# Will this change to a Trainium2 kernel pass its check?

The kernel runs 3 model parts in a row (gpt2xl, stablelm, starcoder3) on the 8 cores of one Trainium2 chip. It is written with Tile and Bass and kept as a source tree under src/, which a build step joins into one file. The check builds it, runs it in the instruction-level simulator with the race detector on, and compares the outputs with a reference. The source before the change passes.

## The change

~~~diff
--- a/src/common/norms.py
+++ b/src/common/norms.py
@@ -60,7 +60,7 @@
         nc.scalar.activation(parts[0], x, ACT.Copy)
         nc.vector.tensor_tensor(parts[1], x, parts[0], ALU.subtract)
         yield
-    total = arena.bank("acc", [128, n], F32)
+    total = arena.bank("odd", [128, n], F32)
     mm.accumulate(cx, total, [(ones[:r, :], part[:r, k, :]) for part in parts for k, r in tiles])
     mean = arena.tile(names + "_mean", [128, n], F32)
     nc.vector.tensor_scalar(mean, total, 1.0 / width, None, ALU.mult)
@@ -69,7 +69,7 @@
     square = arena.tile(names + "_sq", [128, kx, n], BF16)
     nc.scalar.activation(square, c, ACT.Square)
     yield
-    var = arena.bank("acc", [128, n], F32)
+    var = arena.bank("odd", [128, n], F32)
     mm.accumulate(cx, var, [(ones[:r, :], square[:r, k, :]) for k, r in tiles])
     nc.vector.tensor_scalar(mean, var, 1.0 / width, eps, ALU.mult, ALU.add)
     rstd = arena.tile(names + "_rstd", [128, n], F32)
--- a/src/gpt2xl/attention.py
+++ b/src/gpt2xl/attention.py
@@ -22,7 +22,7 @@
     turned = cx.arena.bank("tr", [128, u.j + 1, 128], BF16)
     for b in range(u.j + 1):
         mm.transpose(cx, turned[:, b, :], u.p[:, 128 * b : 128 * b + 128])
-    u.pt = cx.arena.tile("pt", [128, u.j + 1, 128], BF16, u.at % 3)
+    u.pt = cx.arena.tile("pt", [128, u.j + 1, 128], BF16, u.at % 2)
     evac.copy(cx, u.pt, turned)
 def values(cx, st, u):
     if u.h == 0:
--- a/src/gpt2xl/head24.py
+++ b/src/gpt2xl/head24.py
@@ -8,8 +8,10 @@
     cx.nc.gpsimd.memset(st.q24[64:128], 0.0)
     st.k24 = cx.arena.tile("k24", [128, 768], BF16)
     cx.nc.gpsimd.memset(st.k24[64:128], 0.0)
-    st.keys24 = cx.arena.tile("keys24", [96, 768], F32)
-    cx.nc.gpsimd.iota(st.keys24, [[16, 8], [128, 6], [1, 16]], base=0, channel_multiplier=0, allow_small_or_imprecise_dtypes=True)
+    keys = cx.arena.tile("keys24", [96, 768], F32)
+    cx.nc.gpsimd.iota(keys, [[16, 8], [128, 6], [1, 16]], base=0, channel_multiplier=0, allow_small_or_imprecise_dtypes=True)
+    st.mask24 = cx.arena.tile("mask24", [96, 768], BF16)
+    cx.nc.vector.tensor_scalar(st.mask24, keys, st.tok24, MASKED, ALU.is_gt, ALU.mult)
 def project(cx, st):
     w = st.w24
     acc = cx.arena.bank("acc", [96, 2, 64], F32)
@@ -20,8 +22,6 @@
     acc = cx.arena.bank("acc", [64, 96], F32)
     mm.accumulate(cx, acc, [(w[k][:, 0, :], st.hTo[:, k, :]) for k, _ in KP])
     qkv.scaled(cx, st.q24[0:64], acc, cx.vec("q24")[0:64])
-    st.mask24 = cx.arena.tile("mask24", [96, 768], BF16)
-    cx.nc.vector.tensor_scalar(st.mask24, st.keys24, st.tok24, MASKED, ALU.is_gt, ALU.mult)
     yield
 def attend(cx, st):
     nc, ident, kv = cx.nc, cx.consts.ident, cx.ex.boxes["kv24"]
--- a/src/gpt2xl/ln1.py
+++ b/src/gpt2xl/ln1.py
@@ -8,7 +8,7 @@
             t = st.x[j] = cx.arena.tile("xo", [96, D], BF16)
             cx.stream.load(t, [(t[OWN * i : OWN * i + OWN], x[cx.own(128 * i, OWN, OWN), :]) for i in range(TILES)], queues)
         else:
-            t = st.x[j] = cx.arena.tile("x", [128, D], BF16, j)
+            t = st.x[j] = cx.arena.tile("x", [128, D], BF16, j % 5)
             cx.stream.load(t, [(t, x[128 * j : 128 * j + 128, :])], queues)
 def start(cx, st):
     st.hT = cx.arena.tile("hT", [128, 13, 768], BF16)
@@ -22,7 +22,7 @@
     st.stats |= {j: (box[:, j, 0:1], box[:, j, 1:2]) for j in range(TILES)}
 def normalize(cx, st, js):
     for j in js:
-        n = st.n[j] = cx.arena.tile("no" if j == "own" else "n", list(st.x[j].shape), BF16, 0 if j == "own" else j % 4)
+        n = st.n[j] = cx.arena.tile("no" if j == "own" else "n", list(st.x[j].shape), BF16, 0 if j == "own" else j % 3)
         norms.normalize(cx, n, st.x[j], *st.stats[j], act=j in (1, 3, 5))
         yield
 def columns(cx, st, js, ring):
--- a/src/gpt2xl/oproj.py
+++ b/src/gpt2xl/oproj.py
@@ -17,7 +17,7 @@
         mm.transpose(cx, turned[:, k, :], rows[:, 128 * k : 128 * k + 128])
     evac.copy(cx, st.mixT[:, 0:12, own], turned)
     yield
-    y = cx.arena.bank("acc" if n == 32 else "wide", [128, 13, n], F32)
+    y = cx.arena.bank("odd" if n == 32 else "wide", [128, 13, n], F32)
     for m, first, width in KT:
         mm.accumulate(cx, y[:width, m, :], [(st.wo[k][:, first : first + width], st.mixT[:, k, own]) for k, _ in KP])
         if m % 3 == 2:
--- a/src/gpt2xl/plan.py
+++ b/src/gpt2xl/plan.py
@@ -3,29 +3,29 @@
 from src.common.context import BF16, F32
 from src.common.stream import Weights
 from src.gpt2xl.config import CHUNKS, D, FF_LOCAL, FF_OWN, LAST_HEAD, QKV, own_span, span
-LN2_PHASES = {"A": ("attn", "attn"), "B": ("ob", "mlpA")}
+LN2_PHASES = {"A": ("qkv", "qkv"), "B": ("ob", "dn")}
 REGIONS = [
-    Region("x", 3200, "ln1", "qkv", 6), Region("n", 3200, "ln1", "qkv", 4), Region("xo", 3200, "ln1", "qkv"), Region("no", 3200, "ln1", "qkv"),
+    Region("x", 3200, "ln1", "qkv", 5), Region("n", 3200, "ln1", "qkv", 3), Region("xo", 3200, "ln1", "qkv"), Region("no", 3200, "ln1", "qkv"),
     Region("hT", 19968, "ln1", "qkv"), Region("hTo", 2496, "ln1", "qkv"), Region("xbT", 4992, "ln1", "ob"),
     Region("w3", 14976, "ln1", "qkv"), Region("w2", 3328, "ln1", "qkv"), Region("w24", 4992, "ln1", "qkv"), Region("wo", 41600, "ln1", "ob"),
-    Region("wup", 19968, "ln1", "mlpB"), Region("wupL", 6656, "ln1", "mlpA"),
+    Region("wup", 19968, "ln1", "mlpB"), Region("wupL", 6656, "ln1", "dn"),
     Region("wdn", 19200, "attn", "l3c"), Region("wdnL", 6400, "attn", "l3c"),
     Region("qk", 1536, "ln1", "attn", 5), Region("v", 2304, "ln1", "attn"),
-    Region("p", 1536, "qkv", "attn", 3), Region("pt", 1536, "qkv", "attn", 3), Region("mixr", 384, "qkv", "attn", 2),
+    Region("p", 1536, "qkv", "attn", 3), Region("pt", 1536, "qkv", "attn", 2), Region("mixr", 384, "qkv", "attn", 2),
     Region("small", 32, "ln1", "l3c", 9),
-    Region("p24", 1536, "attn", "attn"), Region("pt24", 1536, "attn", "attn"),
+    Region("p24", 1536, "qkv", "qkv"), Region("pt24", 1536, "qkv", "qkv"),
     Region("kvr", 256, "qkv", "attn"), Region("q24", 192, "ln1", "attn"), Region("k24", 1536, "ln1", "attn"),
-    Region("mask24", 1536, "qkv", "attn"), Region("keys24", 3072, "ln1", "qkv"), Region("tok24", 4, "ln1", "qkv"),
-    Region("mixT", 2496, "ln1", "ob"), Region("h2o", 2496, "attn", "mlpA"),
-    Region("hidA", 3072, "mlpA", "mlpA"), Region("hidB", 6144, "mlpB", "l3c"), Region("hidL", 384, "attn", "l3c"),
-    Region("part", 4096, "mlpA", "l3c", 2), Region("xd", 4992, "attn", "l3c"),
-    Region("y0T", 2496, "mlpA", "l3c"), Region("y0r", 3200, "mlpA", "l3c"), Region("y0rB", 3200, "l3b", "l3c", 2),
+    Region("mask24", 1536, "ln1", "qkv"), Region("keys24", 3072, "ln1", "ln1"), Region("tok24", 4, "ln1", "ln1"),
+    Region("mixT", 2496, "ln1", "ob"), Region("h2o", 2496, "qkv", "dn"),
+    Region("hidA", 3072, "attn", "dn"), Region("hidB", 6144, "mlpB", "l3c"), Region("hidL", 384, "qkv", "l3c"),
+    Region("part", 4096, "dn", "l3c", 2), Region("xd", 4992, "qkv", "l3c"),
+    Region("y0T", 2496, "dn", "l3c"), Region("y0r", 3200, "dn", "l3c"), Region("y0rB", 3200, "l3b", "l3c", 2),
     Region("bv", 384, "ln1", "qkv"), Region("bkv", 256, "ln1", "qkv"),
     *(Region("ln2" + c + s, n * own_span(c)[1] * 13, *LN2_PHASES[c]) for c in CHUNKS for s, n in (("_x", 4), ("_t", 4), ("_sq", 2))),
     *(Region("ln2" + c + s, 4 * own_span(c)[1], *LN2_PHASES[c]) for c in CHUNKS for s in ("_mean", "_rstd", "_bits")),
 ]
-BOXES = {"stats1": ([128, 6, 2], "ln1", "qkv", F32), "kv24": ([96, 8, 128], "ln1", "attn"), "mix": ([128, 8, QKV], "ln1", "ob"), "h2A": ([128, 8, 13, 32], "ln1", "mlpA")}
-MIDDLE_BOXES = {"stats2": ([128, 2, 2], "ob", "l2n", F32), "h2B": ([128, 8, 13, 64], "ob", "mlpB"), **{f"part{j}": ([128, D], "ob", "mlpA") for j in (0, 1)},
+BOXES = {"stats1": ([128, 6, 2], "ln1", "qkv", F32), "kv24": ([96, 8, 128], "ln1", "attn"), "mix": ([128, 8, QKV], "ln1", "ob"), "h2A": ([128, 8, 13, 32], "ln1", "attn")}
+MIDDLE_BOXES = {"stats2": ([128, 2, 2], "ob", "l2n", F32), "h2B": ([128, 8, 13, 64], "ob", "mlpB"), **{f"part{j}": ([128, D], "ob", "dn") for j in (0, 1)},
                 "y0_0": ([128, D], "ob", "l3a"), "y0_1": ([128, D], "ob", "l2n")}
 LATE_BOXES = {f"part{j}": ([128, D], "l3a", "l3c") for j in range(2, 6)}
 PUSHES, MIDDLE_PUSHES, LATE_PUSHES = 1 + 1 + 6 + 1, 1 + 2 + 2 + 1, 8
--- a/src/schedule.py
+++ b/src/schedule.py
@@ -11,7 +11,7 @@
 from src.stablelm import down as down2, gate_up, norm as norm2, output as output2, plan as plan2
 from src.stablelm.config import D as D2
 from src.starcoder3 import cache, mix, norm as norm3, oproj as oproj3, plan as plan3, qkv as qkv3, scores
-PHASES = ["ln1", "qkv", "attn", "ob", "mlpA", "mlpB", "l2n", "l2a", "l2b", "l3a", "l3b", "l3c"]
+PHASES = ["ln1", "qkv", "attn", "ob", "dn", "mlpB", "l2n", "l2a", "l2b", "l3a", "l3b", "l3c"]
 RINGS = {"acc": [(0, 1), (1, 1)], "tr": [(2, 1)], "mix": [(3, 1)], "wide": [(4, 2), (6, 2)], "half": [(4, 1), (6, 1)],
          "quad": [(4, 1), (5, 1), (6, 1), (7, 1)], "odd": [(5, 1), (7, 1)], "triple": [(4, 3)], "pair": [(0, 2)]}
 BOXES2 = plan2.BOXES | plan3.EARLY_BOXES
@@ -56,11 +56,12 @@
         gathered1 = nc.dram_tensor("y1_gathered", [2, 128, D2], BF16)
         cx.ex.open(tiles(cx, plan.MIDDLE_BOXES), plan.MIDDLE_PUSHES)
         st.y0 = {j: cx.ex.boxes[f"y0_{j}"] if j < 2 else gathered[j - 2] for j in range(6)}
+        st.y0T = cx.arena.tile("y0T", [128, 13, 96], BF16)
+        run_stages(oproj.chunk(cx, st, "B"))
+        weave(chain(mlp_down.tile(cx, st, "A", 0), mlp_down.tile(cx, st, "A", 1)), ln2.chunk(cx, st, "B"))
+        run_stages(mlp_up.local(cx, st, "B"), mlp_down.finish(cx, st, "A", (0, 1)))
         plan2.down_loads(cx, st2)
-        weave(mlp_up.chunk(cx, st, "A"), (ln2.chunk(cx, st, "B"), 2))
-        st.y0T = cx.arena.tile("y0T", [128, 13, 96], BF16)
-        run_stages(mlp_down.tile(cx, st, "A", 0), mlp_down.tile(cx, st, "A", 1), mlp_up.local(cx, st, "B"))
-        weave(mlp_up.chunk(cx, st, "B"), mlp_down.finish(cx, st, "A", (0, 1)))
+        run_stages(mlp_up.chunk(cx, st, "B"))
         plan3.query_loads(cx, st3, after=st.y0[1])
         plan3.value_loads(cx, st3)
         cx.ex.open(tiles(cx, BOXES2), plan2.PUSHES + plan3.EARLY_PUSHES)
@@ -78,29 +79,27 @@
     ln1.statistics(cx, st)
     cx.vec.turn(cx, vectors[0])
     run_stages(ln1.normalize(cx, st, a), ln1.columns(cx, st, a, "quad"), qkv.third_head(cx, st))
-    weave(qkv.chunk(cx, st, a), (chain(ln1.normalize(cx, st, b), ln1.columns(cx, st, b, "odd")), 2))
-    second = chain(ln1.normalize(cx, st, c), ln1.columns(cx, st, c, "odd"), ln1.normalize(cx, st, ("own",)), ln1.columns(cx, st, "own", "odd"))
+    weave(qkv.chunk(cx, st, a), (chain(ln1.normalize(cx, st, ("own", *b)), ln1.columns(cx, st, "own", "odd"), ln1.columns(cx, st, b, "odd")), 2))
+    second = chain(head24.project(cx, st), ln1.normalize(cx, st, c), ln1.columns(cx, st, c, "odd"), ln1.residual(cx, st))
     weave(qkv.chunk(cx, st, b), (attention.tiles(cx, st, a), 2), (second, 2))
-    weave(qkv.chunk(cx, st, c), chain(head24.project(cx, st), ln1.residual(cx, st)), (attention.tiles(cx, st, b), 2))
-    plan.down_loads(cx, st)
-    plan2.gate_up_loads(cx, st2, (0, 1, 2, 3))
-    plan3.key_value_loads(cx, st3)
     for v in vectors[1:]:
         cx.vec.turn(cx, v)
     ln2.start(cx, st)
     mlp_up.start(cx, st)
-    weave(attention.tiles(cx, st, c), chain(head24.attend(cx, st), oproj.chunk(cx, st, "A")))
-    norm = ln2.chunk(cx, st, "A")
-    steps(norm, 3)
-    weave(norm, oproj.chunk(cx, st, "B"))
+    to_norm = chain(head24.attend(cx, st), oproj.chunk(cx, st, "A"), ln2.chunk(cx, st, "A"))
+    weave(qkv.chunk(cx, st, c), (attention.tiles(cx, st, b), 2), (to_norm, 2))
+    plan.down_loads(cx, st)
+    plan2.gate_up_loads(cx, st2, (0, 1, 2, 3))
+    plan3.key_value_loads(cx, st3)
     run_stages(mlp_up.local(cx, st, "A"))
+    weave(mlp_up.chunk(cx, st, "A"), (attention.tiles(cx, st, c), 2))
 def third_layer(cx, st, st2, st3):
     weave(norm3.run(cx, st3, st.y0[0]), mlp_down.tile(cx, st, "B", 2))
     run_stages(qkv3.run(cx, st3))
-    weave(norm3.residual(cx, st3), mlp_down.tile(cx, st, "B", 3))
-    weave(chain(scores.queries(cx, st3), scores.new_keys(cx, st3), scores.run(cx, st3)), mlp_down.tile(cx, st, "B", 4))
-    weave(mix.run(cx, st3), mlp_down.tile(cx, st, "B", 5))
-    run_stages(mlp_down.finish(cx, st, "B", (2, 3)), output2.run(cx, st2, st.rows["A"]), mlp_down.finish(cx, st, "B", (4, 5)))
+    run_stages(norm3.residual(cx, st3), output2.run(cx, st2, st.rows["A"]), mlp_down.tile(cx, st, "B", 3))
+    weave(chain(scores.queries(cx, st3), scores.new_keys(cx, st3), scores.run(cx, st3)), chain(mlp_down.tile(cx, st, "B", 4), mlp_down.tile(cx, st, "B", 5)))
+    weave(mix.run(cx, st3), mlp_down.finish(cx, st, "B", (2, 3)))
+    run_stages(mlp_down.finish(cx, st, "B", (4, 5)))
     run_stages(mix.columns(cx, st3), oproj3.run(cx, st3))
 def tiles(cx, boxes):
     return {n: cx.arena.tile("box_" + n, s, *(t or [BF16])) for n, (s, _, _, *t) in boxes.items()}
--- a/src/stablelm/plan.py
+++ b/src/stablelm/plan.py
@@ -5,7 +5,7 @@
 EIGHT = ("core_a", "core_b", "hbm")
 SHARDS = {"stablelm_w_gate": (None, EIGHT), "stablelm_w_up": (None, EIGHT), "stablelm_w_down": (EIGHT, None)}
 REGIONS = [
-    Region("wgu", 16 * WIDTH * 2, "attn", "l2a"), Region("wdn2", 6 * D * 2, "mlpA", "l2b"),
+    Region("wgu", 16 * WIDTH * 2, "attn", "l2a"), Region("wdn2", 6 * D * 2, "mlpB", "l2b"),
     Region("n2", 3200, "l2n", "l2n", 2), Region("h2T", 16 * 192 * 2, "l2n", "l2a"),
     Region("silu", 768, "l2a", "l2a", 2), Region("hid2", 6 * 256 * 2, "l2a", "l2b"),
     Region("y1T", 1024, "l3b", "l3c"), Region("y1r", 4096, "l3b", "l3c"),
~~~

## Review

The change moves phases, banks and the order of stages. This first read asks how src/schedule.py orders the stages before the change.

~~~text
$ cat -n src/schedule.py | sed -n '1,80p'
1	from contextlib import ExitStack
2	from types import SimpleNamespace
3	from src.common.arena import Arena, Region, dtype_bytes
4	from src.common.consts import Consts, Vectors
5	from src.common.context import BF16, Context
6	from src.common.exchange import Exchange
7	from src.common.stream import Stream
8	from src.common.weave import by_hand, chain, run as run_stages, steps, weave
9	from src.gpt2xl import attention, head24, ln1, ln2, mlp_down, mlp_up, oproj, plan, qkv
10	from src.gpt2xl.config import D, STEPS
11	from src.stablelm import down as down2, gate_up, norm as norm2, output as output2, plan as plan2
12	from src.stablelm.config import D as D2
13	from src.starcoder3 import cache, mix, norm as norm3, oproj as oproj3, plan as plan3, qkv as qkv3, scores
14	PHASES = ["ln1", "qkv", "attn", "ob", "mlpA", "mlpB", "l2n", "l2a", "l2b", "l3a", "l3b", "l3c"]
15	RINGS = {"acc": [(0, 1), (1, 1)], "tr": [(2, 1)], "mix": [(3, 1)], "wide": [(4, 2), (6, 2)], "half": [(4, 1), (6, 1)],
16	         "quad": [(4, 1), (5, 1), (6, 1), (7, 1)], "odd": [(5, 1), (7, 1)], "triple": [(4, 3)], "pair": [(0, 2)]}
17	BOXES2 = plan2.BOXES | plan3.EARLY_BOXES
18	BOXES3 = plan.LATE_BOXES | plan3.BOXES
19	ALL_BOXES = plan.BOXES | plan.MIDDLE_BOXES | BOXES2 | BOXES3
20	COMMON = [
21	    Region("ones", 256, "ln1", "l3c"), Region("ident", 256, "ln1", "l3c"), Region("causal", 256, "ln1", "attn"),
22	    Region("stack16", 32, "ln1", "l3c"), Region("stack8", 32, "ln1", "l3c"), *(Region(f"vec{i}", 256, "ln1", "l3c") for i in range(4)), *(Region(f"vec{i}_rows", 128, "ln1", "qkv") for i in range(4)),
23	    *(Region("ln_" + n, b, "ln1", "mlpB", 4) for n, b in (("stats", 128), ("mv", 8), ("bits", 4), ("var", 4), ("low", 4))),
24	]
25	def run(tc, ins, outs):
26	    cx = Context(tc, ins, outs)
27	    cx.core, cx.parts, cx.lows = tc.nc.partition_id(), 0, 0
28	    with ExitStack() as stack:
29	        boxes = [Region("box_" + n, shape_bytes(s, *t), a, b) for n, (s, a, b, *t) in ALL_BOXES.items()]
30	        cx.arena = Arena(tc, stack, COMMON + plan.REGIONS + plan2.REGIONS + plan3.REGIONS + boxes, PHASES, RINGS)
31	        cx.stream = Stream(cx)
32	        layers(cx)
33	def layers(cx):
34	    nc = cx.nc
35	    st, st2, st3 = SimpleNamespace(x={}, x2={}, hid={}, sums={}, mix={}, rows={}), SimpleNamespace(wgu=[], parts=[]), SimpleNamespace()
36	    ln1.load(cx, st, ("own",), ("sync", "scalar"))
37	    ln1.load(cx, st, (0, 1))
38	    cx.consts, cx.vec = Consts(cx), Vectors()
39	    vectors = [cx.vec.load(cx, "vec0", plan.early_vectors(cx), "scalar")]
40	    plan.small_loads(cx, st)
41	    plan.qkv_loads(cx, st)
42	    ln1.load(cx, st, (2, 3, 4, 5))
43	    plan.last_head_loads(cx, st)
44	    plan.o_loads(cx, st)
45	    plan.up_loads(cx, st)
46	    vectors += [cx.vec.load(cx, f"vec{i + 1}", v(cx), "sync") for i, v in enumerate((plan.late_vectors, plan2.vectors, plan3.vectors))]
47	    ln1.start(cx, st)
48	    cx.ex = Exchange(cx)
49	    cx.ex.open(tiles(cx, plan.BOXES), plan.PUSHES)
50	    qkv.start(cx, st)
51	    oproj.start(cx, st)
52	    head24.start(cx, st)
53	    with by_hand(cx):
54	        first_half(cx, st, st2, st3, vectors)
55	        gathered = nc.dram_tensor("y0_gathered", [4, 128, D], BF16)
56	        gathered1 = nc.dram_tensor("y1_gathered", [2, 128, D2], BF16)
57	        cx.ex.open(tiles(cx, plan.MIDDLE_BOXES), plan.MIDDLE_PUSHES)
58	        st.y0 = {j: cx.ex.boxes[f"y0_{j}"] if j < 2 else gathered[j - 2] for j in range(6)}
59	        plan2.down_loads(cx, st2)
60	        weave(mlp_up.chunk(cx, st, "A"), (ln2.chunk(cx, st, "B"), 2))
61	        st.y0T = cx.arena.tile("y0T", [128, 13, 96], BF16)
62	        run_stages(mlp_down.tile(cx, st, "A", 0), mlp_down.tile(cx, st, "A", 1), mlp_up.local(cx, st, "B"))
63	        weave(mlp_up.chunk(cx, st, "B"), mlp_down.finish(cx, st, "A", (0, 1)))
64	        plan3.query_loads(cx, st3, after=st.y0[1])
65	        plan3.value_loads(cx, st3)
66	        cx.ex.open(tiles(cx, BOXES2), plan2.PUSHES + plan3.EARLY_PUSHES)
67	        run_stages(norm2.run(cx, st2, st.y0), gate_up.run(cx, st2))
68	        plan3.key_loads(cx, st3)
69	        qkv3.rotation(cx, st3)
70	        cache.start(cx, st3)
71	        run_stages(down2.run(cx, st2, ("spec16", "spec8")), cache.run(cx, st3))
72	        plan3.o_loads(cx, st3, after=cx.ex.boxes["spec8"])
73	        cx.ex.open(tiles(cx, BOXES3) | {"y0_rest": gathered[:], "y1_gathered": gathered1[:]}, plan.LATE_PUSHES + plan2.LATE_PUSHES + plan3.PUSHES)
74	        third_layer(cx, st, st2, st3)
75	    cx.ex.close()
76	def first_half(cx, st, st2, st3, vectors):
77	    a, b, c = STEPS
78	    ln1.statistics(cx, st)
79	    cx.vec.turn(cx, vectors[0])
80	    run_stages(ln1.normalize(cx, st, a), ln1.columns(cx, st, a, "quad"), qkv.third_head(cx, st))
~~~

The lines gave the old order: middle boxes opened after first_half, then mlp_up. The next question is how the arena places regions by phase and handles slots and PSUM rings in src/common/arena.py.

~~~text
$ cat -n src/common/arena.py | sed -n '1,80p'
1	import random
2	from dataclasses import dataclass
3	PARTITION_BYTES = 212_480
4	BANK_BYTES = 2048
5	@dataclass(frozen=True)
6	class Region:
7	    name: str
8	    bytes: int
9	    first: str
10	    last: str
11	    slots: int = 1
12	    @property
13	    def span(self):
14	        return -(-self.bytes // 32) * 32 * self.slots
15	def place(regions, live, rank):
16	    placed, offsets, top = [], {}, 0
17	    for r in sorted(regions, key=rank):
18	        a, b = live[r.name]
19	        at = 0
20	        for lo, hi, first, last in placed:
21	            if first <= b and a <= last and lo < at + r.span:
22	                at = max(at, hi)
23	        offsets[r.name] = at
24	        top = max(top, at + r.span)
25	        placed.append((at, at + r.span, a, b))
26	        placed.sort()
27	    return offsets, top
28	def fit(regions, phases, tries=400):
29	    live = {r.name: (phases.index(r.first), phases.index(r.last)) for r in regions}
30	    best = None
31	    for seed in range(tries):
32	        shake = random.Random(seed)
33	        weight = {r.name: r.span * (1 + (seed > 0) * shake.uniform(-0.6, 0.6)) for r in regions}
34	        offsets, top = place(regions, live, lambda r: (-weight[r.name], r.name))
35	        if best is None or top < best[1]:
36	            best = offsets, top
37	        if top <= PARTITION_BYTES:
38	            return best
39	    raise AssertionError(f"SBUF plan needs {best[1]} bytes per partition")
40	class Arena:
41	    def __init__(self, tc, stack, regions, phases, rings):
42	        self.regions = {r.name: r for r in regions}
43	        self.offsets, self.top = fit(regions, phases)
44	        self.sbuf = stack.enter_context(tc.sbuf_pool(name="arena", bufs=1))
45	        self.psum = stack.enter_context(tc.psum_pool(name="banks", bufs=1))
46	        self.rings, self.turn, self.made = rings, dict.fromkeys(rings, 0), 0
47	    def tile(self, name, shape, dtype, slot=0, at=0):
48	        r = self.regions[name]
49	        size = dtype_bytes(dtype)
50	        for n in shape[1:]:
51	            size *= n
52	        assert at + size <= r.bytes and slot < r.slots, (name, shape, at + size, r.bytes)
53	        self.made += 1
54	        where = self.offsets[name] + slot * (r.span // r.slots) + at
55	        return self.sbuf.tile(list(shape), dtype, offset=where, name=f"{name}_{self.made}", tag=f"{name}_{self.made}")
56	    def bank(self, ring, shape, dtype):
57	        runs = self.rings[ring]
58	        first, count = runs[self.turn[ring] % len(runs)]
59	        self.turn[ring] += 1
60	        size = dtype_bytes(dtype)
61	        for n in shape[1:]:
62	            size *= n
63	        assert size <= count * BANK_BYTES, (ring, shape)
64	        self.made += 1
65	        return self.psum.tile(list(shape), dtype, offset=first * BANK_BYTES, name=f"{ring}_{self.made}", tag=f"{ring}_{self.made}")
66	def dtype_bytes(dtype):
67	    return 4 if "32" in str(dtype) else 2
~~~

Arena offsets come from the sizes and the phase spans of the regions, so a tile used outside its declared phases may share bytes; bank rings turn per ring while banks overlap between rings. This read asks what attention.py uses.

~~~text
$ cat -n src/gpt2xl/attention.py | sed -n '1,80p'
1	from src.common import evac, mm, softmax
2	from src.common.context import ALU, BF16, F32
3	from src.gpt2xl import qkv
4	from src.gpt2xl.config import HEAD, HEADS_OWN, OWN, QKV, mix_place
5	class Unit:
6	    def __init__(self, j, h, at):
7	        self.j, self.h, self.at, self.n = j, h, at, 128 * (j + 1)
8	def scores(cx, st, u):
9	    q, k = qkv.head(st, u.h)
10	    rows = slice(128 * u.j, 128 * u.j + 128)
11	    u.s = cx.arena.bank("wide" if u.n > 512 else "half", [128, u.n], F32)
12	    for lo in range(0, u.n, 512):
13	        hi = min(lo + 512, u.n)
14	        cx.nc.tensor.matmul(u.s[:, lo:hi], q[:, rows], k[:, lo:hi], start=True, stop=True)
15	    cx.nc.tensor.matmul(u.s[:, u.n - 128 :], cx.consts.ident, cx.consts.causal, start=False, stop=True, skip_group_check=True)
16	    if u.h == 0:
17	        st.sums[u.j] = cx.arena.tile("small", [128, HEADS_OWN], F32, u.j % 2)
18	    u.p = cx.arena.tile("p", [128, u.n], BF16, u.at % 3)
19	    low = cx.arena.tile("small", [128, 1], F32, 2 + u.at % 3)
20	    softmax.exponentials(cx, u.p, st.sums[u.j][:, u.h : u.h + 1], u.s, 1.0, low)
21	def turn(cx, st, u):
22	    turned = cx.arena.bank("tr", [128, u.j + 1, 128], BF16)
23	    for b in range(u.j + 1):
24	        mm.transpose(cx, turned[:, b, :], u.p[:, 128 * b : 128 * b + 128])
25	    u.pt = cx.arena.tile("pt", [128, u.j + 1, 128], BF16, u.at % 3)
26	    evac.copy(cx, u.pt, turned)
27	def values(cx, st, u):
28	    if u.h == 0:
29	        st.mix[u.j] = cx.arena.bank("mix", [128, HEADS_OWN, HEAD], F32)
30	    cols = slice(HEAD * u.h, HEAD * u.h + HEAD)
31	    mm.accumulate(cx, st.mix[u.j][:, u.h, :], [(u.pt[:, b, :], st.v[:, b, cols]) for b in range(u.j + 1)])
32	    if u.h == HEADS_OWN - 1:
33	        inv = cx.arena.tile("small", [128, HEADS_OWN], F32, 5 + u.j % 2)
34	        cx.nc.vector.reciprocal(inv, st.sums[u.j])
35	        out = cx.arena.tile("mixr", [128, HEADS_OWN, HEAD], BF16, u.j % 2)
36	        cx.nc.vector.tensor_tensor(out, st.mix[u.j], inv.unsqueeze(2).to_broadcast([128, HEADS_OWN, HEAD]), ALU.mult)
37	        box = cx.ex.boxes["mix"][mix_place(u.j) : mix_place(u.j) + OWN]
38	        cx.ex.scatter_side(box, out.rearrange("p h e -> p (h e)"))
39	def tiles(cx, st, js):
40	    units = [Unit(j, h, HEADS_OWN * j + h) for j in js for h in range(HEADS_OWN)]
41	    for i in range(len(units) + 3):
42	        if i < len(units):
43	            scores(cx, st, units[i])
44	        if 2 <= i < len(units) + 2:
45	            turn(cx, st, units[i - 2])
46	        if i >= 3:
47	            values(cx, st, units[i - 3])
48	        yield
~~~

The schedule lines showed ln1 stages reordered by the change. This read asks which slots of x and n ln1.py holds, and until which stage each is read.

~~~text
$ cat -n src/gpt2xl/ln1.py | sed -n '1,70p'
1	from src.common import evac, mm, norms
2	from src.common.context import BF16, F32
3	from src.gpt2xl.config import D, EPS, KT, OWN, PIECES, ROW_CHUNKS, TILES
4	def load(cx, st, tiles, queues=("sync",)):
5	    x = cx.ins["gpt2xl_x"]
6	    for j in tiles:
7	        if j == "own":
8	            t = st.x[j] = cx.arena.tile("xo", [96, D], BF16)
9	            cx.stream.load(t, [(t[OWN * i : OWN * i + OWN], x[cx.own(128 * i, OWN, OWN), :]) for i in range(TILES)], queues)
10	        else:
11	            t = st.x[j] = cx.arena.tile("x", [128, D], BF16, j)
12	            cx.stream.load(t, [(t, x[128 * j : 128 * j + 128, :])], queues)
13	def start(cx, st):
14	    st.hT = cx.arena.tile("hT", [128, 13, 768], BF16)
15	    st.hTo = cx.arena.tile("hTo", [128, 13, 96], BF16)
16	    for t in (st.hT, st.hTo):
17	        cx.nc.gpsimd.memset(t[64:128, 12], 0.0)
18	    st.n, st.stats = {}, {}
19	def statistics(cx, st):
20	    box = cx.ex.boxes["stats1"]
21	    st.stats["own"] = norms.share_row_stats(cx, st.x["own"], ROW_CHUNKS, EPS, box, 0)
22	    st.stats |= {j: (box[:, j, 0:1], box[:, j, 1:2]) for j in range(TILES)}
23	def normalize(cx, st, js):
24	    for j in js:
25	        n = st.n[j] = cx.arena.tile("no" if j == "own" else "n", list(st.x[j].shape), BF16, 0 if j == "own" else j % 4)
26	        norms.normalize(cx, n, st.x[j], *st.stats[j], act=j in (1, 3, 5))
27	        yield
28	def columns(cx, st, js, ring):
29	    gain, bias = (lambda k: cx.vec("g_a", k)), (lambda k: cx.vec("b_a", k))
30	    if js == "own":
31	        yield from norms.rows_to_columns(cx, st.hTo, [(st.n["own"], 0)], PIECES, gain, bias, ring)
32	    else:
33	        first = 128 * js[0]
34	        tiles = [(st.n[j], 128 * j - first) for j in js]
35	        yield from norms.rows_to_columns(cx, st.hT[:, :, first : first + 128 * len(js)], tiles, PIECES, gain, bias, ring)
36	def residual(cx, st):
37	    st.xbT = cx.arena.tile("xbT", [128, 13, 96], F32)
38	    for g in (0, 7):
39	        turned = cx.arena.bank("acc", [128, 7, 96], BF16)
40	        for k, first, rows in KT[g : g + 7]:
41	            mm.transpose(cx, turned[:rows, k - g, :], st.x["own"][:, first : first + rows])
42	        for k, first, rows in KT[g : g + 7]:
43	            evac.shift(cx, st.xbT[:rows, k, :], turned[:rows, k - g, :], cx.vec("b_o", k)[:rows], act=g == 0)
44	        yield
~~~

The change keeps qkv.chunk woven three times with other stages. This read asks which banks and tiles src/gpt2xl/qkv.py takes and how its steps are cut by yields.

~~~text
$ cat -n src/gpt2xl/qkv.py | sed -n '1,80p'
1	from src.common import evac, mm
2	from src.common.context import ALU, BF16, F32
3	from src.gpt2xl.config import KP, QKV
4	def start(cx, st):
5	    nc = cx.nc
6	    st.q01, st.q2, *st.k = (cx.arena.tile("qk", [128, 768], BF16, i) for i in range(5))
7	    for t, rows in ((st.q2, slice(64, 128)), (st.k[0], slice(64, 128)), (st.k[1], slice(0, 64)), (st.k[2], slice(64, 128))):
8	        nc.gpsimd.memset(t[rows], 0.0)
9	    st.v = cx.arena.tile("v", [128, 6, QKV], BF16)
10	    st.w2 = cx.arena.tile("w2", [128, 13, 128], BF16)
11	def third_head(cx, st):
12	    for lo, w in zip((0, 6), st.w3.tiles):
13	        n = w.shape[1]
14	        cx.nc.vector.tensor_copy(st.w2[:, lo : lo + n].rearrange("p k (i e) -> p k i e", i=2), w[:, :, 0:2, 128:192])
15	    yield
16	def scaled(cx, out, in_, bias):
17	    cx.nc.vector.tensor_scalar(out, in_, bias, 0.125, ALU.add, ALU.mult)
18	def chunk(cx, st, js):
19	    first, count = 128 * js[0], 128 * len(js)
20	    cols, w, v = slice(first, first + count), st.w3, cx.vec
21	    lhs = {"q01": lambda k: w[k][:, 0, 0:128], "k01": lambda k: w[k][:, 1, 0:128], "q2": lambda k: st.w2[:, k, :]}
22	    for m, at in lhs.items():
23	        acc = cx.arena.bank("acc", [128, count], F32)
24	        mm.accumulate(cx, acc, [(at(k), st.hT[:, k, cols]) for k, _ in KP])
25	        if m == "q01":
26	            scaled(cx, st.q01[:, cols], acc, v("q01"))
27	        elif m == "k01":
28	            for h, rows in enumerate((slice(0, 64), slice(64, 128))):
29	                evac.shift(cx, st.k[h][rows, cols], acc[rows], v("k01")[rows], act=True)
30	        else:
31	            scaled(cx, st.q2[0:64, cols], acc[0:64], v("q2")[0:64])
32	            evac.shift(cx, st.k[2][0:64, cols], acc[64:128], v("q2")[64:128], act=True)
33	        yield
34	    for j in js:
35	        acc = cx.arena.bank("acc", [128, QKV], F32)
36	        mm.accumulate(cx, acc, [(st.hT[:, k, 128 * j : 128 * j + 128], w[k][:, 2, :]) for k, _ in KP])
37	        cx.nc.vector.tensor_tensor(st.v[:, j, :], acc, st.bv, ALU.add)
38	        yield
39	def head(st, h):
40	    return (st.q2 if h == 2 else st.q01), st.k[h]
~~~

The change moves the output projection for chunk A to the odd ring, next to attention. This read asks what oproj.py reads, writes and holds across its yields.

~~~text
$ cat -n src/gpt2xl/oproj.py | sed -n '1,60p'
1	from src.common import evac, mm
2	from src.common.context import ALU, BF16, F32
3	from src.gpt2xl.config import KP, KT, mix_place, own_span
4	def start(cx, st):
5	    st.mixT = cx.arena.tile("mixT", [128, 13, 96], BF16)
6	    cx.nc.gpsimd.memset(st.mixT[64:128, 12, :], 0.0)
7	def split_rows(op, *aps):
8	    op(*(a[:, 0:12] for a in aps))
9	    op(*(a[0:64, 12:13] for a in aps))
10	def chunk(cx, st, name):
11	    nc, (o, n) = cx.nc, own_span(name)
12	    own = slice(o, o + n)
13	    base = mix_place(o // 16)
14	    rows = cx.ex.boxes["mix"][base : base + n].rearrange("p r c -> p (r c)")
15	    turned = cx.arena.bank("tr", [128, 12, n], BF16)
16	    for k in range(12):
17	        mm.transpose(cx, turned[:, k, :], rows[:, 128 * k : 128 * k + 128])
18	    evac.copy(cx, st.mixT[:, 0:12, own], turned)
19	    yield
20	    y = cx.arena.bank("acc" if n == 32 else "wide", [128, 13, n], F32)
21	    for m, first, width in KT:
22	        mm.accumulate(cx, y[:width, m, :], [(st.wo[k][:, first : first + width], st.mixT[:, k, own]) for k, _ in KP])
23	        if m % 3 == 2:
24	            yield
25	    x = st.x2[name] = cx.arena.tile("ln2" + name + "_x", [128, 13, n], F32)
26	    nc.vector.memset(x[64:128, 12:13, :], 0.0)
27	    split_rows(lambda a, b, c: nc.vector.tensor_tensor(a, b, c, ALU.add), x, y, st.xbT[:, :, own])
28	    yield
~~~

The arena lines showed that the plan's phases decide sharing. This read asks for the full region and box tables and the load functions of the gpt2xl plan.

~~~text
$ cat -n src/gpt2xl/plan.py | sed -n '1,80p'
1	import numpy as np
2	from src.common.arena import Region
3	from src.common.context import BF16, F32
4	from src.common.stream import Weights
5	from src.gpt2xl.config import CHUNKS, D, FF_LOCAL, FF_OWN, LAST_HEAD, QKV, own_span, span
6	LN2_PHASES = {"A": ("attn", "attn"), "B": ("ob", "mlpA")}
7	REGIONS = [
8	    Region("x", 3200, "ln1", "qkv", 6), Region("n", 3200, "ln1", "qkv", 4), Region("xo", 3200, "ln1", "qkv"), Region("no", 3200, "ln1", "qkv"),
9	    Region("hT", 19968, "ln1", "qkv"), Region("hTo", 2496, "ln1", "qkv"), Region("xbT", 4992, "ln1", "ob"),
10	    Region("w3", 14976, "ln1", "qkv"), Region("w2", 3328, "ln1", "qkv"), Region("w24", 4992, "ln1", "qkv"), Region("wo", 41600, "ln1", "ob"),
11	    Region("wup", 19968, "ln1", "mlpB"), Region("wupL", 6656, "ln1", "mlpA"),
12	    Region("wdn", 19200, "attn", "l3c"), Region("wdnL", 6400, "attn", "l3c"),
13	    Region("qk", 1536, "ln1", "attn", 5), Region("v", 2304, "ln1", "attn"),
14	    Region("p", 1536, "qkv", "attn", 3), Region("pt", 1536, "qkv", "attn", 3), Region("mixr", 384, "qkv", "attn", 2),
15	    Region("small", 32, "ln1", "l3c", 9),
16	    Region("p24", 1536, "attn", "attn"), Region("pt24", 1536, "attn", "attn"),
17	    Region("kvr", 256, "qkv", "attn"), Region("q24", 192, "ln1", "attn"), Region("k24", 1536, "ln1", "attn"),
18	    Region("mask24", 1536, "qkv", "attn"), Region("keys24", 3072, "ln1", "qkv"), Region("tok24", 4, "ln1", "qkv"),
19	    Region("mixT", 2496, "ln1", "ob"), Region("h2o", 2496, "attn", "mlpA"),
20	    Region("hidA", 3072, "mlpA", "mlpA"), Region("hidB", 6144, "mlpB", "l3c"), Region("hidL", 384, "attn", "l3c"),
21	    Region("part", 4096, "mlpA", "l3c", 2), Region("xd", 4992, "attn", "l3c"),
22	    Region("y0T", 2496, "mlpA", "l3c"), Region("y0r", 3200, "mlpA", "l3c"), Region("y0rB", 3200, "l3b", "l3c", 2),
23	    Region("bv", 384, "ln1", "qkv"), Region("bkv", 256, "ln1", "qkv"),
24	    *(Region("ln2" + c + s, n * own_span(c)[1] * 13, *LN2_PHASES[c]) for c in CHUNKS for s, n in (("_x", 4), ("_t", 4), ("_sq", 2))),
25	    *(Region("ln2" + c + s, 4 * own_span(c)[1], *LN2_PHASES[c]) for c in CHUNKS for s in ("_mean", "_rstd", "_bits")),
26	]
27	BOXES = {"stats1": ([128, 6, 2], "ln1", "qkv", F32), "kv24": ([96, 8, 128], "ln1", "attn"), "mix": ([128, 8, QKV], "ln1", "ob"), "h2A": ([128, 8, 13, 32], "ln1", "mlpA")}
28	MIDDLE_BOXES = {"stats2": ([128, 2, 2], "ob", "l2n", F32), "h2B": ([128, 8, 13, 64], "ob", "mlpB"), **{f"part{j}": ([128, D], "ob", "mlpA") for j in (0, 1)},
29	                "y0_0": ([128, D], "ob", "l3a"), "y0_1": ([128, D], "ob", "l2n")}
30	LATE_BOXES = {f"part{j}": ([128, D], "l3a", "l3c") for j in range(2, 6)}
31	PUSHES, MIDDLE_PUSHES, LATE_PUSHES = 1 + 1 + 6 + 1, 1 + 2 + 2 + 1, 8
32	def early_vectors(cx):
33	    v = {k[7:]: a for k, a in cx.ins.items() if k.startswith("gpt2xl_")}
34	    q, k = v["b_q"], v["b_k"]
35	    return [("g_a", [(0, 0, v["g_a"])]), ("b_a", [(0, 0, v["b_a"])]), ("q01", [(0, 0, q[cx.own(0, QKV, 128)])]), ("k01", [(0, 0, k[cx.own(0, QKV, 128)])]),
36	            ("q2", [(0, 0, q[cx.own(128, QKV, 64)]), (1, 0, k[cx.own(128, QKV, 64)])]), ("q24", [(0, 0, q[LAST_HEAD:])]), ("b_o", [(0, 0, v["b_o"])])]
37	def late_vectors(cx):
38	    v = {k[7:]: a for k, a in cx.ins.items() if k.startswith("gpt2xl_")}
39	    return [*((n, [(0, 0, v[n])]) for n in ("g_m", "b_m", "b_down")), ("b_up", [(0, 0, v["b_up"][cx.own(0, FF_OWN, FF_OWN)])]),
40	            ("b_upL", [(0, 0, v["b_up"][8 * FF_OWN :])])]
41	def small_loads(cx, st):
42	    ins, load = cx.ins, cx.stream.load
43	    st.bv = cx.arena.tile("bv", [128, QKV], BF16)
44	    load(st.bv, [(st.bv, ins["gpt2xl_b_v"][cx.own(0, QKV, QKV)].partition_broadcast(128))], ("scalar",))
45	    st.bkv = cx.arena.tile("bkv", [96, 2, 64], BF16)
46	    load(st.bkv, [(st.bkv[:, i], ins["gpt2xl_" + n][LAST_HEAD:].partition_broadcast(96)) for i, n in enumerate(("b_k", "b_v"))], ("scalar",))
47	    numbers = np.array([[128 * j + 16 * c + a for j in range(6) for a in range(16)] for c in range(8)], np.float32)
48	    table = cx.nc.inline_tensor(numbers, "own_tokens")
49	    st.tok24 = cx.arena.tile("tok24", [96, 1], F32)
50	    load(st.tok24, [(st.tok24, table[cx.own(0, 1, 1), :].rearrange("o p -> p o"))], ("scalar",))
51	def qkv_loads(cx, st):
52	    names, ins = ("w_q", "w_k", "w_v"), cx.ins
53	    st.w3 = Weights(cx, "w3", [3, QKV], [((i,), ins["gpt2xl_" + n][:, cx.own(0, QKV, QKV)]) for i, n in enumerate(names)], D, (6,))
54	def last_head_loads(cx, st):
55	    names, ins = ("w_q", "w_k", "w_v"), cx.ins
56	    st.w24 = Weights(cx, "w24", [3, 64], [((i,), ins["gpt2xl_" + n][:, LAST_HEAD:]) for i, n in enumerate(names)], D)
57	def o_loads(cx, st):
58	    st.wo = Weights(cx, "wo", [D], [((), cx.ins["gpt2xl_w_o"])], D, (3, 6, 9))
59	def up_loads(cx, st):
60	    up = cx.ins["gpt2xl_w_up"]
61	    st.wup = Weights(cx, "wup", [FF_OWN], [((), up[:, cx.own(0, FF_OWN, FF_OWN)])], D, (6,))
62	    st.wupL = Weights(cx, "wupL", [FF_LOCAL], [((), up[:, 8 * FF_OWN :])], D)
63	def down_loads(cx, st):
64	    down = cx.ins["gpt2xl_w_down"]
65	    st.wdn = Weights(cx, "wdn", [D], [((), down[cx.own(0, FF_OWN, FF_OWN), :])], FF_OWN, (3,))
66	    st.wdnL = Weights(cx, "wdnL", [D], [((), down[8 * FF_OWN :, :])], FF_LOCAL)
~~~

The schedule and plan files name chunks and steps by constants. This read asks for STEPS, CHUNKS and spans in src/gpt2xl/config.py.

~~~text
$ cat -n src/gpt2xl/config.py | sed -n '1,60p'
1	from src.common.context import ktiles
2	TOKENS, D, HEAD, FF = 768, 1600, 64, 6400
3	HEADS_OWN, OWN = 3, 16
4	QKV = HEADS_OWN * HEAD
5	LAST_HEAD = 24 * HEAD
6	FF_OWN, FF_LOCAL = 768, 256
7	TILES = TOKENS // 128
8	STEPS = ((0, 1), (2, 3), (4, 5))
9	CHUNKS = {"A": (0, 1), "B": (2, 3, 4, 5)}
10	EPS = 1e-5
11	KT = ktiles(D)
12	KP = [(k, 128) for k in range(13)]
13	ROW_CHUNKS = [(400 * i, 400 * i + 400) for i in range(4)]
14	PIECES = [[(first, rows, 0)] for _, first, rows in KT]
15	DOWN_CUT = 400
16	def span(chunk):
17	    js = CHUNKS[chunk]
18	    return 128 * js[0], 128 * len(js)
19	def own_span(chunk):
20	    js = CHUNKS[chunk]
21	    return OWN * js[0], OWN * len(js)
22	def mix_place(j):
23	    return OWN * j if j < 2 else 64 + OWN * (j - 2)
~~~

With j % 5, x[5] takes the slot of x[0] at src/gpt2xl/ln1.py:11, and the load comes in src/schedule.py:42 before normalize reads x[0] at line 80. This read asks whether src/common/stream.py issues or defers that load.

~~~text
$ cat -n src/common/stream.py | sed -n '1,80p'
1	from src.common.context import BF16
2	RING = 24
3	RUN = 400
4	class Stream:
5	    def __init__(self, cx):
6	        self.cx, self.loads = cx, 0
7	        self.ring = [cx.tc.alloc_semaphore(f"stream{i}") for i in range(RING)]
8	    def load(self, tile, pieces, queues=("sync",), after=None, short=False):
9	        sem = self.ring[self.loads % RING]
10	        self.loads += 1
11	        if short:
12	            pieces = [p for piece in pieces for p in short_runs(*piece)]
13	        with self.cx.tc.tile_critical(name=f"load{self.loads}", done={(sem, 16 * len(pieces)): [tile]}):
14	            if after is not None:
15	                self.cx.nc.sync.keepalive_nop([self.cx.nc.sync.lower_ap(after)])
16	            for i, (dst, src) in enumerate(pieces):
17	                getattr(self.cx.nc, queues[i % len(queues)]).dma_start(dst, src).then_inc(sem, 16)
18	def short_runs(dst, src):
19	    n = src.shape[-1]
20	    if n <= RUN:
21	        return [(dst, src)]
22	    step = -(-n // -(-n // RUN))
23	    index = (slice(None),) * (len(src.shape) - 1)
24	    return [(dst[(*index, slice(c, min(n, c + step)))], src[(*index, slice(c, min(n, c + step)))]) for c in range(0, n, step)]
25	def tiled(dst, src, n):
26	    full = n // 128
27	    pieces = [(dst[:, :full], src[: 128 * full].rearrange("(k p) c -> p k c", p=128))] if full else []
28	    return pieces + ([(dst[: n % 128, full], src[128 * full : n])] if n % 128 else [])
29	class Weights:
30	    def __init__(self, cx, region, shape, sources, rows, cuts=(), pad=True, after=None):
31	        self.parts, self.tiles, kt = [], [], -(-rows // 128)
32	        bounds = [0, *cuts, kt]
33	        size = 2
34	        for n in shape:
35	            size *= n
36	        for lo, hi in zip(bounds, bounds[1:]):
37	            t = cx.arena.tile(region, [128, hi - lo, *shape], BF16, at=lo * size)
38	            if pad and hi == kt and rows % 128:
39	                cx.nc.gpsimd.memset(t[rows % 128 :, hi - lo - 1], 0.0)
40	            pieces = []
41	            for index, src in sources:
42	                pieces += tiled(t[(slice(None), slice(None), *index)], src[128 * lo : min(rows, 128 * hi)], min(rows, 128 * hi) - 128 * lo)
43	            cx.stream.load(t, pieces, after=after, short=True)
44	            self.tiles.append(t)
45	            self.parts += [t[:, k] for k in range(hi - lo)]
46	    def __getitem__(self, k):
47	        return self.parts[k]
~~~

The arena passes each tile an explicit offset. This search asks where docs/ tells of release of an overlapping tile.

~~~text
$ grep -rnE 'release|overlap|manual_schedule' docs
(library or docs, not printed)
~~~

The load at src/common/stream.py:13-17 is started inside tile_critical. The search pointed to docs/trainium-docs/programming-models/02-tile.md. This read asks what happens when an older tile is read after an overlapping tile was written.

~~~text
$ cat -n docs/trainium-docs/programming-models/02-tile.md | sed -n '30,105p'
(library or docs, not printed)
~~~

The Tile page showed that, for tiles placed with offset=, a tile's first write waits until tiles written earlier on its bytes had their last use, so x[5] likely waits for normalize of x[0] and does not overwrite it. This search asks for every Region and phase name in src/starcoder3.

~~~text
$ grep -rnE 'Region\(|BOXES|"(mlpA|mlpB|l2n|l3a|l3b|l3c)"|PUSHES|SCALE|^[A-Z_0-9, ]+ = ' src/starcoder3
src/starcoder3/config.py:1:TOKENS, D, OWN_COLS, Y1 = 24, 3072, 384, 2048
src/starcoder3/config.py:2:SEQS, PAST, HEAD, GROUP = 3, 1408, 128, 12
src/starcoder3/config.py:3:KEYS = PAST + 1
src/starcoder3/config.py:4:BLOCKS = PAST // 128
src/starcoder3/config.py:5:PAIRS = 2 * SEQS
src/starcoder3/config.py:6:EPS, SCALE = 1e-5, 0.088388348
src/starcoder3/config.py:7:KT = [(k % 16, 128) for k in range(24)]
src/starcoder3/config.py:8:ROUNDS = ((0, 1, 2, 3), (4, 5))
src/starcoder3/plan.py:5:EIGHT = ("core_a", "core_b", "hbm")
src/starcoder3/plan.py:6:SHARDS = {"starcoder3_" + n: s for n, s in {
src/starcoder3/plan.py:9:REGIONS = [
src/starcoder3/plan.py:10:    Region("wq3", 24 * OWN_COLS * 2, "mlpB", "l3a"), Region("wkv3", 24 * 64 * 2, "attn", "l3a"), Region("wo3", 24 * OWN_COLS * 2, "l3a", "l3c"),
src/starcoder3/plan.py:11:    Region("kn", BLOCKS * 128 * 2, "l2b", "l3a", 6), Region("kT3", PAIRS * KEYS * 2, "l2b", "l3b"), Region("v3", BLOCKS * 128 * 2, "mlpB", "l3c", PAIRS),
src/starcoder3/plan.py:12:    Region("rot", 256, "l2b", "l3b"), Region("sgn", 4, "l2b", "l3a"), Region("bo3", OWN_COLS * 2, "mlpB", "l3b"),
src/starcoder3/plan.py:13:    Region("x3T", 768, "l3a", "l3b"), Region("h3T", 1152, "l3a", "l3a"), Region("x3r", D * 2, "l3b", "l3b"), Region("x3o", OWN_COLS * 4, "l3b", "l3c"),
src/starcoder3/plan.py:14:    *(Region("ln3" + n, size, "l3a", "l3a") for n, size in (("_c", 1536), ("_sq", 768), ("_t", 1536), ("_mean", 96), ("_rstd", 96), ("_bits", 96))),
src/starcoder3/plan.py:15:    Region("q3T", 3 * TOKENS * 2, "l3a", "l3a"), Region("kv3T", TOKENS * 2, "l3a", "l3a"), Region("q3r", 448 * 2, "l3a", "l3b"),
src/starcoder3/plan.py:16:    Region("qp", PAIRS * 32 * 2, "l3b", "l3b"), Region("kn3", PAIRS * 2, "l3b", "l3b"),
src/starcoder3/plan.py:17:    Region("p3", KEYS * 2, "l3b", "l3c", 2), Region("pt3", BLOCKS * 128 * 2, "l3c", "l3c", 2), Region("ptl", 256, "l3c", "l3c", 2),
src/starcoder3/plan.py:18:    Region("mix3", 144, "l3c", "l3c"), Region("mix3r", OWN_COLS * 2, "l3c", "l3c"), Region("m3T", 24 * TOKENS * 2, "l3c", "l3c"), Region("y2o", OWN_COLS * 2, "l3c", "l3c"), Region("y2c", 144, "l3c", "l3c", 2),
src/starcoder3/plan.py:20:EARLY_BOXES = {"spec16": ([128, Y1], "l2n", "l3a"), "spec8": ([64, Y1], "l2n", "l3a")}
src/starcoder3/plan.py:21:BOXES = {"q3": ([24, OWN_COLS], "l3a", "l3b"), "kv3": ([1, 3, 2, 8, 32], "l3a", "l3c"), "m3": ([24, 8, OWN_COLS], "l3a", "l3c"),
src/starcoder3/plan.py:22:         "y2": ([24, 8, OWN_COLS], "l3a", "l3c")}
src/starcoder3/plan.py:23:EARLY_PUSHES, PUSHES = 2, 2 + 1 + 1
src/starcoder3/scores.py:3:from src.starcoder3.config import HEAD, KEYS, PAIRS, PAST, ROUNDS, SCALE
src/starcoder3/scores.py:37:        softmax.exponentials(cx, p, sums, s[:rows], SCALE, low)
~~~

Still open are fragmentation in fit and reuse of a stream semaphore. The check is to show whether the changed kernel passes.

## Verdict

1. The change moves head24.attend, oproj A and ln2 A into the third qkv weave, moves head24.project from the third to the second, weaves mlp_up A with the last attention, and delays oproj B.
2. x[5] shares the slot of x[0] (ln1.py:11). The Tile page makes its first write wait for the last use of x[0]; normalize of x[0] uses stats1 and x[0], so no cycle shows. Slots n%3 are read by columns before reuse. The last reader of a pt slot (attention.py:46-47) is issued before its next writer.
3. oproj A holds its bank over yields (oproj.py:20-24). It is now bank 5 or 7; attention of tiles 2 and 3 needs 384 and 512 columns, so half, banks 4 and 6; qkv.chunk takes acc. oproj B holds wide alone.
4. Phases agree with the new order: mask24 is written in start, ln2A lies in qkv.
5. Memory weighs most: phase qkv sums to about 207 thousand bytes against 212480. Fragmentation was not computed and stays open, as does stream semaphore reuse after a later x[5]. The fit likely succeeds within 400 tries, so the kernel likely passes.

Forecast: passes.

## The check

~~~text
tile_stack_gpt2xl_stablelm_starcoder3.py: 37 modules, 1255 lines
Relative error of output 0 in the simulator: 3.837e-03
Relative error of output 1 in the simulator: 5.464e-03
Relative error of output 2 in the simulator: 6.046e-03
1 passed
~~~

## What the pass rests on

The check passed. In the changed kernel the bank of oproj chunk A lives over four yields beside qkv.chunk. This run asks whether ring odd at that one line is what keeps the order on the tensor engine free of a cycle.

The ring odd gives oproj chunk A a bank outside acc. With acc, y is taken in round 3 of the third weave and has columns m 0 to 8 after round 4. The qkv.chunk steps of rounds 4 and 5 take the next two acc turns; the second is the bank of y. Its first matmul waits for the last use of y, while the matmuls m 9 to 12 stand later in the fixed order of PE. The build should report a deadlock from Tile's scheduler.

~~~diff
--- a/src/gpt2xl/oproj.py
+++ b/src/gpt2xl/oproj.py
@@ -17,7 +17,7 @@
         mm.transpose(cx, turned[:, k, :], rows[:, 128 * k : 128 * k + 128])
     evac.copy(cx, st.mixT[:, 0:12, own], turned)
     yield
-    y = cx.arena.bank("odd" if n == 32 else "wide", [128, 13, n], F32)
+    y = cx.arena.bank("acc" if n == 32 else "wide", [128, 13, n], F32)
     for m, first, width in KT:
         mm.accumulate(cx, y[:width, m, :], [(st.wo[k][:, first : first + width], st.mixT[:, k, own]) for k, _ in KP])
         if m % 3 == 2:
~~~

A deadlock at the build is likely, reported by Tile's scheduler as a wait for a tile slot of an acc bank: the last qkv.chunk step should wait for y of oproj chunk A, whose matmuls come later on PE.

~~~text
tile_stack_gpt2xl_stablelm_starcoder3.py: 37 modules, 1255 lines
E   concourse.bass_interp.DeadlockException: Deadlock detected!
E   Tile wgu_207_1404 (needed by I-3932, InstRemoteWaitInc from src/common/stream.py:13) is waiting for a slot of tag 'wgu_207' (without tag= or offset=, a tile's tag is its name) of pool 'arena' (bufs=1); live tiles on the bytes of that tag's free slots: w3_13_169, w3_14_176.
E   Tile wq3_306_2308 (needed by I-3967, InstRemoteWaitInc from src/common/stream.py:13) is waiting for a slot of tag 'wq3_306' (without tag= or offset=, a tile's tag is its name) of pool 'arena' (bufs=1); live tiles on the bytes of that tag's free slots: wo_20_218.
E   Tile wq3_307_2314 (needed by I-3972, InstRemoteWaitInc from src/common/stream.py:13) is waiting for a slot of tag 'wq3_307' (without tag= or offset=, a tile's tag is its name) of pool 'arena' (bufs=1); live tiles on the bytes of that tag's free slots: wo_20_218, wo_21_226.
E   Tile v3_308_2320 (needed by I-3977, InstRemoteWaitInc from src/common/stream.py:13) is waiting for a slot of tag 'v3_308' (without tag= or offset=, a tile's tag is its name) of pool 'arena' (bufs=1); live tiles on the bytes of that tag's free slots: wo_21_226, wo_22_234.
E   Tile v3_309_2321 (needed by I-3982, InstRemoteWaitInc from src/common/stream.py:13) is waiting for a slot of tag 'v3_309' (without tag= or offset=, a tile's tag is its name) of pool 'arena' (bufs=1); live tiles on the bytes of that tag's free slots: wo_22_234.
E   Tile v3_310_2322 (needed by I-3987, InstRemoteWaitInc from src/common/stream.py:13) is waiting for a slot of tag 'v3_310' (without tag= or offset=, a tile's tag is its name) of pool 'arena' (bufs=1); live tiles on the bytes of that tag's free slots: wo_22_234.
E   Tile v3_311_2323 (needed by I-3992, InstRemoteWaitInc from src/common/stream.py:13) is waiting for a slot of tag 'v3_311' (without tag= or offset=, a tile's tag is its name) of pool 'arena' (bufs=1); live tiles on the bytes of that tag's free slots: wo_22_234, wo_23_242.
E   Tile v3_312_2324 (needed by I-3997, InstRemoteWaitInc from src/common/stream.py:13) is waiting for a slot of tag 'v3_312' (without tag= or offset=, a tile's tag is its name) of pool 'arena' (bufs=1); live tiles on the bytes of that tag's free slots: wo_23_242.
E   Tile v3_313_2325 (needed by I-4002, InstRemoteWaitInc from src/common/stream.py:13) is waiting for a slot of tag 'v3_313' (without tag= or offset=, a tile's tag is its name) of pool 'arena' (bufs=1); live tiles on the bytes of that tag's free slots: wo_23_242.
E   Tile wgu_208_1412 (needed by I-3937, InstRemoteWaitInc from src/common/stream.py:13) is waiting for a slot of tag 'wgu_208' (without tag= or offset=, a tile's tag is its name) of pool 'arena' (bufs=1); live tiles on the bytes of that tag's free slots: hT_30_312, w3_14_176.
E   Tile wgu_209_1420 (needed by I-3942, InstRemoteWaitInc from src/common/stream.py:13) is waiting for a slot of tag 'wgu_209' (without tag= or offset=, a tile's tag is its name) of pool 'arena' (bufs=1); live tiles on the bytes of that tag's free slots: hT_30_312.
E   Tile acc_191_1227 (needed by I-1228, InstMatmult from src/common/mm.py:4) is waiting for a slot of tag 'acc_191' (without tag= or offset=, a tile's tag is its name) of pool 'banks' (bufs=1); live tiles on the bytes of that tag's free slots: acc_184_1071.
E   If tiles on the same bytes must be live at the same time, give one of them other bytes, for example with offset= or a larger ring window.
Core 0 deadlocked waiting for tile slot wgu_207_1404 (space=SB, bytes=1507328, tag=Some("wgu_207_arena_102")) in I-3932
Core 0 deadlocked waiting for tile slot wq3_306_2308 (space=SB, bytes=1179648, tag=Some("wq3_306_arena_102")) in I-3967
Core 0 deadlocked waiting for tile slot wq3_307_2314 (space=SB, bytes=1179648, tag=Some("wq3_307_arena_102")) in I-3972
Core 0 deadlocked waiting for tile slot v3_308_2320 (space=SB, bytes=360448, tag=Some("v3_308_arena_102")) in I-3977
Core 0 deadlocked waiting for tile slot v3_309_2321 (space=SB, bytes=360448, tag=Some("v3_309_arena_102")) in I-3982
Core 0 deadlocked waiting for tile slot v3_310_2322 (space=SB, bytes=360448, tag=Some("v3_310_arena_102")) in I-3987
Core 0 deadlocked waiting for tile slot v3_311_2323 (space=SB, bytes=360448, tag=Some("v3_311_arena_102")) in I-3992
Core 0 deadlocked waiting for tile slot v3_312_2324 (space=SB, bytes=360448, tag=Some("v3_312_arena_102")) in I-3997
Core 0 deadlocked waiting for tile slot v3_313_2325 (space=SB, bytes=360448, tag=Some("v3_313_arena_102")) in I-4002
Core 0 deadlocked waiting for tile slot wgu_208_1412 (space=SB, bytes=1507328, tag=Some("wgu_208_arena_102")) in I-3937
Core 0 deadlocked waiting for tile slot wgu_209_1420 (space=SB, bytes=1507328, tag=Some("wgu_209_arena_102")) in I-3942
Core 0 deadlocked waiting for tile slot acc_191_1227 (space=PSUM, bytes=262144, tag=Some("acc_191_banks_105")) in I-1228
(cores stuck: [0]; every core's waits and its program are in check.log)
1 failed
~~~

## Why

In src/gpt2xl/oproj.py, chunk A fills its bank y over four yields. The change weaves it with qkv.chunk, which takes an acc bank at every step, and moves y to ring odd, bank 5 or 7, while the scores of attention tiles 2 and 3 use half, banks 4 and 6. Putting only y back on acc turned the pass into a deadlock of Tile's scheduler at the build: acc_191, needed by a matmul, waited for acc_184. By the traced order these are the bank of the last qkv.chunk step and y, whose matmuls m 9 to 12 are written later. The runs do not isolate the x and pt slots, the new phases or the SBUF fit. In these versions, oproj chunk A built where no woven stage took its bank again before its last use, and failed where, by that order, qkv.chunk did.

Read before the verdict: src/schedule.py:1-80, src/common/arena.py:1-80, src/gpt2xl/attention.py:1-80, src/gpt2xl/ln1.py:1-70, src/gpt2xl/qkv.py:1-80, src/gpt2xl/oproj.py:1-60, src/gpt2xl/plan.py:1-80, src/gpt2xl/config.py:1-60, src/common/stream.py:1-80, docs/trainium-docs/programming-models/02-tile.md:30-105.
